# Will this change to a Trainium2 kernel pass its check?

The kernel runs 3 model parts in a row (qformer, siglip, santa) on the 8 cores of one Trainium2 chip. It is written with Tile and Bass and kept as a source tree under src/, which a build step joins into one file. The check builds it, runs it in the instruction-level simulator with the race detector on, and compares the outputs with a reference. The source before the change passes.

## The change

~~~diff
--- a/src/common/exchange.py
+++ b/src/common/exchange.py
@@ -31,6 +31,13 @@
             self.c.remote_dma(place(rank), given, remote_sem=self.sem[name], **self._to(arm, 0))
             if not rank:
                 self.c.wait_inc(self.sem[name], 4 * 16 + 4 * 8, acquire=[got])
+    def within_pair(self, name, got, given):
+        for arm in self.k.tc.SwitchCoreId([POOL], n=128):
+            rank = arm.logical % 8
+            e = rank % 2
+            for h in (1 - e, e):
+                self.c.remote_dma(got[:, e, :], given[h][:], remote_sem=self.sem[name], **self._to(arm, rank - e + h))
+        self.c.wait_inc(self.sem[name], 2 * 16, acquire=[got[:]])
     def on_first(self, engine):
         for arm in self.k.tc.SwitchCoreId([engine], n=128):
             if not arm.logical % 8:
--- a/src/common/norm.py
+++ b/src/common/norm.py
@@ -25,13 +25,12 @@
     if callable(x):
         near, total = view(norm.near, own), x
         dve.wait(*ready)
-        pe.wait(dve.did(total(near)))
+        ready = [dve.did(total(near))]
         x, a = total(None)
         dve.wait(dve.did(a))
-    else:
-        pe.wait(*ready)
     if fill:
         fill.pop(0)(s)
+    pe.wait(*ready)
     a = pe.did(chain(nc, mean, [(ones[:], near[:, j, :]) for j in [*range(own), *range(twice)]]))
     dve.wait(a)
     centered = dve.did(nc.vector.scalar_tensor_tensor(cen, over(mean, own), -1.0 / (128 * n), x, ALU.mult, ALU.add))
@@ -57,4 +56,6 @@
     dve.wait(a, g)
     for lo, hi in zip(cuts, cuts[1:]):
         emit(lo, hi, out[:, lo:hi, :], over(rstd, hi - lo))
+    if fill:
+        fill.pop(0)(s)
 
--- a/src/common/setup.py
+++ b/src/common/setup.py
@@ -35,6 +35,7 @@
         s.pool.settle()
         s.pool.did(nc.gpsimd.memset(k.stack4.raw[:], 0.0))
     k.act_pid = act.partition_id()
+    qformer_load.memory(k, p, k.stream)
     qformer_load.norm_vectors(k, k.stack2)
     more_vectors(k, "vectors2", act, k.stack2)
 def more_vectors(k, name, queue, stack, extra=()):
--- a/src/main.py
+++ b/src/main.py
@@ -2,7 +2,9 @@
 ALL = ("core_a", "core_b", "hbm")
 def input_shard_spec():
     cols, rows, vec = (None, ALL), (ALL, None), (ALL,)
-    spec = {"qformer_mem": rows, "qformer_w_up": cols, "qformer_b_up": vec, "qformer_w_down": rows}
+    spec = {"qformer_w_up": cols, "qformer_b_up": vec, "qformer_w_down": rows}
+    pairs = ("core_a", "core_b")
+    spec |= {"qformer_mem": ("hbm", None), "qformer_w_ck": (None, pairs), "qformer_w_cv": (None, pairs), "qformer_b_ck": (pairs,), "qformer_b_cv": (pairs,)}
     for n in ("q", "k", "v"):
         spec |= {"siglip_w_" + n: cols, "siglip_b_" + n: vec}
     past = (ALL, None, None, None)
--- a/src/qformer/cross_attention.py
+++ b/src/qformer/cross_attention.py
@@ -12,8 +12,8 @@
     a = s.pe.did(chain(k.nc, ps, [(p.w_cq[:, j, :], p.x[0].block(j)) for j in range(6)]))
     heads.queries(k, s, p, ps, a, lambda lo, hi: p.b_cq.col(0, lo, hi), 1)
 def run(k, s, p):
-    kT = p.kT[:].rearrange("p r c -> p (r c)")
+    kT, v = (t[:].rearrange("p e r -> p (e r)") for t in (p.kT, p.v))
     units = [(p.qz[:, u, :], kT, []) for u in range(3)]
-    a = attend(k, s, units, 8, (heads.whole(lambda t: p.v[:, t, :]), []), SCALE, CROSS, k.attn.views(3, 8), heads.finish(k, s, p))
+    a = attend(k, s, units, 8, (heads.whole(lambda t: v[:, 128 * t : 128 * t + 128]), []), SCALE, CROSS, k.attn.views(3, 8), heads.finish(k, s, p))
     s.hand(p.mix_give, a)
 
--- a/src/qformer/layer.py
+++ b/src/qformer/layer.py
@@ -12,33 +12,32 @@
         inputs.turn_x(k, s, p)
     with Section(k, "q_self") as s:
         work = self_attention.project(k, s, p)
-        self_attention.run(k, s, p, work, lambda s: memory.turn(k, s, p))
+        self_attention.run(k, s, p, work)
     k.x.scatter("mix0", p.mix_got[0][:], p.mix_give[:])
 def first_out(k, p):
     with Section(k, "q_keys") as s:
-        memory.keys_out(k, s, p, 0, memory.keys(k, s, p, 0, range(4)))
+        memory.turn(k, s, p)
         inputs.turn_own(k, s, p, 3, k.stack2.turn(k, s, 4))
+        memory.keys(k, s, p, 0, 4)
     with Section(k, "q_out0") as s:
         ps, a = project(k, s, lambda c: p.w_o[:, c, :], lambda c: p.mix_got[0][:, c, :], 8, 6, 0)
         marks = []
-        def rest(s):
-            memory.keys(k, s, p, 1, (0,), 9, 11)
-            marks.append(memory.keys(k, s, p, 1, (1, 2, 3)))
-        fill = [lambda s: memory.keys(k, s, p, 1, (0,), 0, 3), lambda s: memory.keys(k, s, p, 1, (0,), 3, 9), rest]
+        fill = [lambda s: memory.keys(k, s, p, 4, 6), lambda s: memory.keys(k, s, p, 6, 8)]
+        fill += [lambda s: marks.append(memory.keys(k, s, p, 8, 11)), lambda s: memory.keys_out(k, s, p, 1, marks[0])]
         residual.close(k, s, p, ps, (a,), ("q_g_a", "q_b_a", None), fill)
-        memory.keys_out(k, s, p, 1, marks[-1])
+        memory.keys_out(k, s, p, 0, marks[0])
     p.x[0].send(k)
-    k.x.scatter("k", p.kT[:], p.k_give[:])
+    k.x.within_pair("k", p.kT, p.k_give)
 def cross_queries(k, p):
     with Section(k, "q_cross_q") as s:
-        memory.values(k, s, p, 0)
-        memory.values(k, s, p, 1)
-        s.hand(p.v_give, (s.act, s.act.n))
+        memory.values(k, s, p)
+        for give in p.v_give:
+            s.hand(give, (s.act, s.act.n), (s.dve, s.dve.n))
         cross_attention.queries(k, s, p)
-        s.dve.wait(k.stack3.turn(k, s, 4))
+        s.dve.wait(k.stack3.turn(k, s, 1))
         s.dve.did(k.nc.vector.tensor_tensor(p.xb[:], p.xb[:], k.wide("q_b_co", 32), ALU.add))
         warm(k, 6)
-    k.x.scatter("v", p.v[:], p.v_give[:])
+    k.x.within_pair("v", p.v, p.v_give)
 def cross_half(k, p):
     with Section(k, "q_cross") as s:
         s.act.touch(k.attn.pT, k.attn.recip)
--- a/src/qformer/load.py
+++ b/src/qformer/load.py
@@ -1,5 +1,4 @@
 from concourse import bass
-from src.common.stream import RUN
 def own_columns(pid):
     return bass.ds(pid // 2 * 192 + pid % 2 * 64, 128)
 def blocks(k, name):
@@ -15,6 +14,8 @@
 def norm_vectors(k, stack):
     for n in ("b_o", "g_a", "b_a"):
         stack.add("q_" + n, k.ins["qformer_" + n][:], 6)
+    for h in range(2):
+        stack.add(f"q_b_ck{h}", k.ins["qformer_b_ck"][64 * h : 64 * h + 128], 1)
     stack.add("q_b_cq", k.ins["qformer_b_cq"][own_columns(k.act_pid)], 1)
     return stack.parts
 def later_vectors(k, stack):
@@ -25,21 +26,19 @@
     own = own_columns(k.pid)
     parts = [(t, t[:], blocks(k, n)[:, :, own]) for n, t in (("w_k", p.w_k), ("w_q", p.w_q), ("w_v", p.w_v))]
     return [*parts, (p.row_v, p.row_v[:], k.ins["qformer_b_v"][own].unsqueeze(0))]
-def half(k, st, name, pair, i, run=RUN):
-    st.load(pair[i], (pair[i][:], blocks(k, name)[:, :, 384 * i : 384 * i + 384]), run=run)
+def memory(k, p, st):
+    src = k.ins["qformer_mem"].rearrange("(t p) f -> p t f", p=128)
+    for t, cols in zip(p.mem_nat, (slice(0, 768), slice(768, 1408))):
+        st.load(t, (t[:], src[:, :, cols]), queue=k.nc.scalar)
 def first(k, p, st):
     x = k.ins["qformer_x"]
-    row = lambda name: k.ins["qformer_" + name][:].unsqueeze(0)
-    st.load(p.mem_nat, (p.mem_nat[:], k.ins["qformer_mem"][:, :]))
-    st.load(p.rows, (p.rows[:, 0:768], row("b_ck")), (p.rows[:, 768:1536], row("b_cv")))
-    half(k, st, "w_ck", p.w_ck, 0)
+    st.load(p.w_ck, (p.w_ck[:], blocks(k, "w_ck")))
     st.load(p.x_own, (p.x_own[0:12, :], x[bass.ds(k.pid * 12, 12), :]), (p.x_own[12:32, :], x[bass.ds(k.pid * 20 + 96, 20), :]))
     out_weights(k, "w_o", p.w_o, st)
-    half(k, st, "w_ck", p.w_ck, 1)
-    half(k, st, "w_cv", p.w_cv, 0, run=128)
 def cross(k, p, st):
+    st.load(p.w_cv, (p.w_cv[:], blocks(k, "w_cv")))
+    st.load(p.row_cv, (p.row_cv[:], k.ins["qformer_b_cv"][:].unsqueeze(0)))
     st.load(p.w_cq, (p.w_cq[:], blocks(k, "w_cq")[:, :, own_columns(k.pid)]))
-    half(k, st, "w_cv", p.w_cv, 1)
 def out_weights(k, name, t, st):
     src = k.ins["qformer_" + name].rearrange("(j r) c -> r j c", r=192)
     st.load(t, *[(t[:, e::2, :], src[64 * e : 64 * e + 128, :, :]) for e in range(2)])
--- a/src/qformer/memory.py
+++ b/src/qformer/memory.py
@@ -1,36 +1,53 @@
+from concourse import mybir
 from src.common.matmul import chain
 from src.common.turn import turn_blocks
-from src.common.warm import BANK
-from src.qformer.plan import MEMORY
-def starts(c):
-    return c // 2 * 192 + c % 2 * 64
+from src.qformer.plan import KEYS, TURN, VALUES
+ALU = mybir.AluOpType
+ACT = mybir.ActivationFunctionType
 def turn(k, s, p):
-    for bank, (lo, hi) in ((MEMORY[0], (0, 8)), (BANK, (8, 11))):
-        ps, ins = turn_blocks(k, [p.mem_nat[:, 128 * j : 128 * j + 128] for j in range(lo, hi)], bank, 128)
+    freed = []
+    for g, lo in enumerate(range(0, 11, 2)):
+        hi = min(lo + 2, 11)
+        nat, first = (p.mem_nat[0], 0) if hi <= 6 else (p.mem_nat[1], 6)
+        if g >= len(TURN):
+            s.pe.wait(freed[g - len(TURN)])
+        views = [nat[:, t, 128 * (j - first) : 128 * (j - first) + 128] for j in range(lo, hi) for t in range(4)]
+        ps, ins = turn_blocks(k, views, TURN[g % len(TURN)], 128)
         a = s.pe.did(ins)
-        s.dve.wait(a)
-        s.dve.did(k.nc.vector.tensor_copy(p.memT[:, lo:hi, :], ps))
-def keys(k, s, p, b, tiles, lo=0, hi=11):
-    nc, ps = k.nc, k.arena.bank(MEMORY[b])
-    for t in tiles:
-        at, here = starts(4 * b + t), ps[:, 128 * t : 128 * t + 128]
-        w, col = p.w_ck[at // 384], at % 384
-        ins = chain(nc, here, [(w[:, j, col : col + 128], p.memT[:, j, :]) for j in range(lo, hi)], start=lo == 0, stop=False)
-        if hi == 11:
-            ins = nc.tensor.matmul(here, lhsT=p.rows[:, at : 128 + at], rhs=k.consts.ones[0:1, :], start=False, stop=True)
+        line, copy = (s.dve, k.nc.vector.tensor_copy) if g % 2 else (s.act, k.nc.scalar.copy)
+        line.wait(a)
+        freed.append(line.did(copy(p.memT[:, lo:hi, :].rearrange("p j (t r) -> p (j t) r", r=128), ps)))
+    s.pe.wait(*freed[-2:])
+    for bank, mark in zip(TURN, [*freed[4:6], *freed[2:4]]):
+        s.hand(bank, mark)
+def keys(k, s, p, lo, hi):
+    for j in range(lo, hi):
+        for h in range(2):
+            ins = k.nc.tensor.matmul(k.arena.bank(KEYS[h]), lhsT=p.w_ck[:, j, 64 * h : 64 * h + 128], rhs=p.memT[:, j, :], start=j == 0, stop=j == 10)
     return s.pe.did(ins)
-def keys_out(k, s, p, b, ready):
-    s.act.wait(ready)
-    ps = k.arena.bank(MEMORY[b])
-    a = s.act.did(k.nc.scalar.copy(p.k_give[:, 4 * b : 4 * b + 4, :], ps.rearrange("p (s r) -> p s r", r=128)))
-    s.hand(MEMORY[b], a)
-def values(k, s, p, b):
+def keys_out(k, s, p, h, ready):
+    ps, bias, give = k.arena.bank(KEYS[h]), k.col(f"q_b_ck{h}"), p.k_give[h]
+    line = (s.act, s.dve)[h]
+    line.wait(ready)
+    if h:
+        a = line.did(k.nc.vector.tensor_scalar(give[:], ps, bias, None, ALU.add))
+    else:
+        a = line.did(k.nc.scalar.activation(give[:], ps, ACT.Identity, bias=bias))
+    s.hand(KEYS[h], a)
+    s.hand(give, a)
+def values(k, s, p):
     nc = k.nc
-    ps = k.arena.bank(MEMORY[b])[:, 0:384]
-    chain(nc, ps, [(p.memT[:, j, :], p.w_cv[b][:, j, :]) for j in range(11)], stop=False)
-    a = s.pe.did(nc.tensor.matmul(ps, lhsT=k.consts.ones[0:1, :], rhs=p.rows[:, 768 + 384 * b : 1152 + 384 * b], start=False, stop=True))
-    give = p.v_give[:].rearrange("p (j e) c -> p j e c", e=2)
-    s.act.wait(a)
-    for e in range(2):
-        s.act.did(nc.scalar.copy(give[:, 2 * b : 2 * b + 2, e, :], ps.rearrange("p (j c) -> p j c", c=192)[:, :, 64 * e : 64 * e + 128]))
+    for b, bank in enumerate(VALUES):
+        ps = k.arena.bank(bank)[:, 0:384].rearrange("p (t c) -> p t c", c=192)
+        for t in range(2):
+            at = 128 * (2 * b + t)
+            chain(nc, ps[:, t, :], [(p.memT[:, j, at : at + 128], p.w_cv[:, j, :]) for j in range(11)], stop=False)
+            ins = nc.tensor.matmul(ps[:, t, :], lhsT=k.consts.ones[0:1, :], rhs=p.row_cv[:], start=False, stop=True)
+        a = s.pe.did(ins)
+        line, copy = (s.dve, nc.vector.tensor_copy) if b else (s.act, nc.scalar.copy)
+        line.wait(a)
+        for h in range(2):
+            out = p.v_give[h][:, 256 * b : 256 * b + 256].rearrange("p (t c) -> p t c", c=128)
+            a = line.did(copy(out, ps[:, :, 64 * h : 64 * h + 128]))
+        s.hand(bank, a)
 
--- a/src/qformer/plan.py
+++ b/src/qformer/plan.py
@@ -4,35 +4,36 @@
 from src.common.halves import Gathered, Scattered
 SELF = Rings(rows=(0, 1), shifted=(2, 3), sums=(5,), outputs=(4,))
 CROSS = Rings(rows=(0, 1), shifted=(2, 3), sums=(5,), outputs=(4, 6))
-MEMORY = (6, 5)
+TURN = (6, 7, 0, 1)
+KEYS, VALUES = (6, 5), (0, 4)
 CUTS = (0, 3, 6)
 class Plan:
     def __init__(self, m):
         p = m.early.put
+        self.w_q, self.w_k, self.w_v, self.w_cq = (p(n, [128, 6, 128], BF) for n in ("w_q", "w_k", "w_v", "w_cq"))
         self.x_nat = [p("x_nat0", [96, 768], BF), p("x_nat1", [80, 768], BF), p("x_nat2", [80, 768], BF)]
         self.x_own = p("x_own", [32, 768], BF)
-        self.mem_nat = p("mem_nat", [128, 1408], BF)
-        self.w_ck, self.w_cv = ([p(f"{n}{half}", [128, 11, 384], BF) for half in (0, 1)] for n in ("w_ck", "w_cv"))
+        self.mem_nat = [p("mem_nat0", [128, 4, 768], BF), p("mem_nat1", [128, 4, 640], BF)]
+        self.w_ck, self.w_cv = (p(n, [128, 11, 192], BF) for n in ("w_ck", "w_cv"))
+        self.memT = p("memT", [128, 11, 512], BF)
         p = m.outs.put
         self.w_o, self.w_co = (p(n, [128, 8, 768], BF) for n in ("w_o", "w_co"))
         p = m.kept.put
         self.y0T = p("y0T", [128, 6, 32], BF)
         self.y0 = p("y0", [32, 768], BF)
         p = m.work.put
-        self.w_q, self.w_k, self.w_v, self.w_cq = (p(n, [128, 6, 128], BF) for n in ("w_q", "w_k", "w_v", "w_cq"))
         self.w_up = p("w_up", [128, 6, 384], BF)
         self.w_down = p("w_down", [128, 3, 768], BF)
         self.xT = p("xT", [128, 6, 256], BF)
-        self.memT = p("memT", [128, 11, 128], BF)
-        self.row_v, self.rows = p("q_row_v", [1, 128], BF), p("q_rows", [1, 768 * 2], BF)
+        self.row_v, self.row_cv = p("q_row_v", [1, 128], BF), p("q_row_cv", [1, 192], BF)
         self.masked_bias = p("masked_bias", [128, 2], F32)
         self.b_cq, self.b_up = Carried(p, "c_b_cq", 1), Carried(p, "c_b_up", 3)
         self.qz = p("qz", [128, 3, 128], BF)
-        self.kT = p("kT", [128, 8, 128], BF)
-        self.v = p("v", [128, 8, 128], BF)
+        self.kT = p("kT", [128, 2, 512], BF)
+        self.v = p("v", [128, 2, 4 * 128], BF)
         self.kT_self = p("kT_self", [128, 256], BF)
         self.v_self = p("v_self", [128, 2, 128], BF)
-        self.k_give, self.v_give = p("k_give", [128, 8, 128], BF), p("v_give", [128, 8, 128], BF)
+        self.k_give, self.v_give = ([p(f"{n}_give{h}", [128, 512], BF) for h in range(2)] for n in "kv")
         self.mix_give = p("mix_give", [128, 8, 32], BF)
         self.mix_got = [p(f"mix_got{n}", [128, 8, 32], BF) for n in (0, 1)]
         self.xb = p("xb", [128, 6, 32], F32)
--- a/src/qformer/self_attention.py
+++ b/src/qformer/self_attention.py
@@ -13,6 +13,7 @@
     m = pe.did(chain(nc, kps, [(p.w_k[:, j, :], p.xT[:, j, :]) for j in range(6)]))
     n = pe.did(chain(nc, qps, [(p.w_q[:, j, :], p.xT[:, j, :]) for j in range(6)]))
     turned = k.stack.turn(k, s, 6)
+    s.hand(6, turned)
     for line in (act, s.dve, s.pool):
         line.wait(turned)
     act.wait(m)
@@ -28,13 +29,12 @@
             act.wait(m)
             made.append(act.did(nc.scalar.copy(p.v_self[:], vps)))
     return keys, units, values, made
-def run(k, s, p, work, beside):
+def run(k, s, p, work):
     keys, units, values, made = work
     values(0)
     units = [(p.qz[:, u, :], p.kT_self[:], [keys, *units[u]]) for u in range(3)]
     groups = heads.whole(lambda t: p.v_self[:, t, :])
-    nothing = lambda s: None
-    fill = [nothing, lambda s: values(1), nothing, beside]
+    fill = [lambda s: None, lambda s: values(1)]
     a = attend(k, s, units, 2, (groups, made), SCALE, SELF, k.attn.views(3, 2), heads.finish(k, s, p), fill)
     s.hand(p.mix_give, a)
 
--- a/src/schedule.py
+++ b/src/schedule.py
@@ -24,7 +24,7 @@
 class Memory:
     def __init__(self, a):
         self.kept = a.region("kept", 25 * 1024)
-        self.early = a.region("early", 42752)
+        self.early = a.region("early", 43520)
         self.outs = a.region("outs", 24576)
         self.siglip = a.region("siglip", 29120)
         self.siglip_out = a.region("siglip_out", 20736)
@@ -38,7 +38,7 @@
         put = m.kept.put
         self.sems = {n: tc.alloc_semaphore("line_" + n) for n in ("pe", "act", "dve", "pool")}
         self.consts, self.norm, self.attn = Consts(self, put), Norm(put), Scratch(put)
-        self.stack, self.stack2, self.stack3, self.stack4 = (Stack(put, f"stack{i}", n) for i, n in enumerate((3, 19, 39, 100)))
+        self.stack, self.stack2, self.stack3, self.stack4 = (Stack(put, f"stack{i}", n) for i, n in enumerate((3, 21, 39, 100)))
         columns = Columns(self.stack, self.stack2, self.stack3, self.stack4)
         self.col, self.wide, self.cols, self.col16 = columns.col, columns.wide, columns.cols, columns.col16
         self.stream, self.warm = Stream(self), Warm(put, BF)
~~~

## Review

The change moves tiles between regions, rebuilds the memory path and adds the exchange within_pair. In which order does src/schedule.py run the stages up to cross_queries, and where does it place the regions early, outs, work and kept?

~~~text
$ cat -n src/schedule.py | sed -n '1,80p'
1	from src.common.arena import BF, Arena
2	from src.common.attend import Scratch
3	from src.common.consts import Consts
4	from src.common.exchange import SP, Exchanges
5	from src.common.lines import Section
6	from src.common.norm import Norm
7	from src.common.rows_out import natural, store
8	from src.common.setup import more_vectors, setup
9	from src.common.stream import Stream
10	from src.common.warm import Warm
11	from src.common.vectors import Columns, Stack
12	from src.qformer import layer as qformer
13	from src.qformer import load as qformer_load
14	from src.qformer.plan import Plan as QformerPlan
15	from src.santa import layer as santa
16	from src.santa import load as santa_load
17	from src.santa import residual as santa_residual
18	from src.santa.plan import Plan as SantaPlan
19	from src.siglip import layer as siglip
20	from src.siglip import load as siglip_load
21	from src.siglip import residual as siglip_residual
22	from src.siglip.pack import pack
23	from src.siglip.plan import Plan as SiglipPlan
24	class Memory:
25	    def __init__(self, a):
26	        self.kept = a.region("kept", 25 * 1024)
27	        self.early = a.region("early", 42752)
28	        self.outs = a.region("outs", 24576)
29	        self.siglip = a.region("siglip", 29120)
30	        self.siglip_out = a.region("siglip_out", 20736)
31	        self.work = a.region("work", 62 * 1024)
32	        self.last = self.work.again(36 * 1024)
33	class State:
34	    def __init__(self, tc, ins, outs):
35	        self.tc, self.nc, self.ins, self.outs = tc, tc.nc, ins, outs
36	        self.arena = Arena(self.nc)
37	        self.memory = m = Memory(self.arena)
38	        put = m.kept.put
39	        self.sems = {n: tc.alloc_semaphore("line_" + n) for n in ("pe", "act", "dve", "pool")}
40	        self.consts, self.norm, self.attn = Consts(self, put), Norm(put), Scratch(put)
41	        self.stack, self.stack2, self.stack3, self.stack4 = (Stack(put, f"stack{i}", n) for i, n in enumerate((3, 19, 39, 100)))
42	        columns = Columns(self.stack, self.stack2, self.stack3, self.stack4)
43	        self.col, self.wide, self.cols, self.col16 = columns.col, columns.wide, columns.cols, columns.col16
44	        self.stream, self.warm = Stream(self), Warm(put, BF)
45	        self.y0_all = self.nc.dram_tensor("y0_all", [8, 32, 768], BF)
46	        self.y1_all = self.nc.dram_tensor("y1_all", [8, 32, 1152], BF)
47	        self.v_rows = self.nc.dram_tensor("v_rows", [12, 128], BF)
48	        self.w_rest = self.nc.dram_tensor("w_rest", [128, 1152], BF)
49	def between(k, p, s):
50	    with Section(k, "q_end") as sec:
51	        a = qformer.close(k, sec, p)
52	        siglip_residual.enter(k, sec, s, p.y0T, a)
53	    s.x[0].send(k)
54	def last(k, s, t):
55	    with Section(k, "s_end") as sec:
56	        santa_residual.enter(k, sec, t, s.y1T, siglip.close(k, sec, s))
57	    t.h.send(k)
58	    k.x.scatter("t_res", t.res_got[:], t.res_give[:].rearrange("p (s f) -> p s f", s=8))
59	def run(tc, ins, outs):
60	    k = State(tc, ins, outs)
61	    m, st = k.memory, k.stream
62	    p, s, t = QformerPlan(m), SiglipPlan(m), SantaPlan(m)
63	    with tc.manual_schedule():
64	        halves = [*p.x, p.y, *s.x, s.y, t.h]
65	        names = ["k", "v", "mix0", "mix1", "y0", "s_mix", "y1", "t_res", "t_q", "t_mix", "t_y", *[n for h in halves for n in h.names()]]
66	        k.x = Exchanges(k, names, [*p.shared(), *s.shared(), *t.shared(), k.y0_all, k.y1_all])
67	        setup(k, p)
68	        qformer_load.first(k, p, st)
69	        qformer.self_half(k, p)
70	        st.after(p.mix_got[0])
71	        qformer_load.cross(k, p, st)
72	        qformer_load.later_vectors(k, k.stack3)
73	        more_vectors(k, "vectors3", k.nc.sync, k.stack3)
74	        qformer.first_out(k, p)
75	        extra = [*siglip_load.vectors(k, k.stack4), *santa_load.vectors(k, t, k.stack4)]
76	        more_vectors(k, "vectors4", k.nc.sync, k.stack4, extra)
77	        siglip_load.out_rest(k, st)
78	        qformer.cross_queries(k, p)
79	        st.after(p.v)
80	        qformer_load.late(k, p, st)
~~~

Lines 59 to 80 of src/schedule.py gave the order up to cross_queries, and lines 26 to 32 placed the regions. Reuse by address was not fully shown. What follows line 80, and which tiles of later plans are loaded there?

~~~text
$ cat -n src/schedule.py | sed -n '80,128p'
80	        qformer_load.late(k, p, st)
81	        santa_load.loads(k, t, st, ("w_k",))
82	        qformer.cross_half(k, p)
83	        st.after(p.mix_got[1])
84	        qformer_load.ffn_weights(k, p, st)
85	        qformer.second_out(k, p)
86	        st.after(p.x[1].all[1])
87	        siglip_load.loads(k, s, st)
88	        siglip_load.up_rest(k, s, st)
89	        qformer.ffn(k, p)
90	        pack(k, s)
91	        st.after(p.y.got[1])
92	        siglip_load.out_weights(k, s, st, slice(0, 4))
93	        siglip_load.down_rest(k, s, st)
94	        between(k, p, s)
95	        st.after(s.x[0].all[1])
96	        siglip_load.out_weights(k, s, st, slice(4, 8))
97	        siglip_load.up_weights(k, s, st)
98	        siglip.attention(k, s)
99	        natural(k, "y0_rows", p.y0T, p.y0, 6, (3,))
100	        st.after(s.mix_got)
101	        siglip_load.down_weights(k, s, st)
102	        santa_load.loads(k, t, st, ("w_v",))
103	        siglip.out(k, s)
104	        st.after(s.x[1].all[1])
105	        santa_load.cache(k, "k_past", t.k_nat, st)
106	        for i in range(2):
107	            santa_load.half(k, st, "w_q", t.w_q, i)
108	        k.x.to_first("y0", k.y0_all[:, :, :], lambda r: k.y0_all[r], p.y0[:], behind=s.x[1].all[1])
109	        siglip.ffn(k, s)
110	        santa.turn_keys(k, t)
111	        st.after(s.y.got[1])
112	        santa_load.cache(k, "v_past", t.v_nat, st)
113	        last(k, s, t)
114	        st.after(t.h.all[1])
115	        for i in range(2):
116	            santa_load.half(k, st, "w_o", t.w_o, i)
117	        santa.new_tokens(k, t)
118	        santa.queries_half(k, t)
119	        natural(k, "y1_rows", s.y1T, s.y1, 9, (6, 7))
120	        k.x.to_first("y1", k.y1_all[:, :, :], lambda r: k.y1_all[r], s.y1[:], behind=t.q_got)
121	        santa.attention_half(k, t)
122	        for _ in k.x.on_first(SP):
123	            store(k, k.outs[0], k.y0_all)
124	            store(k, k.outs[1], k.y1_all)
125	        santa.out_half(k, t)
126	        for _ in k.x.on_first(SP):
127	            santa.store(k, t, outs[2])
128	        k.x.close()
~~~

Line 62 of src/schedule.py builds SiglipPlan and SantaPlan, imported at lines 23 and 18, over the same memory as QformerPlan. Which tiles does src/siglip/plan.py place over early, and which over work?

~~~text
$ cat -n src/siglip/plan.py | sed -n '1,34p'
1	from src.common.arena import BF, F32
2	from src.common.attend import Rings
3	from src.common.carry import Carried
4	from src.common.halves import Gathered, Scattered
5	CUTS = (0, 5, 9)
6	ATTEND = Rings(rows=(0, 1, 7), shifted=(2, 3), sums=(5,), outputs=(6, 4))
7	class Plan:
8	    def __init__(self, m):
9	        p = m.siglip.put
10	        self.w_qkv = p("s_w_qkv", [128, 9, 4, 108], BF)
11	        self.w_up = p("s_w_up", [128, 9, 512], BF)
12	        self.w_down = p("s_w_down", [128, 4, 1152], BF)
13	        p = m.early.again(24576).put
14	        self.w_raw = [p(f"s_raw_{n}", [128, 9, 144], BF) for n in ("q", "k", "v")]
15	        self.up_rest, self.down_rest = p("s_up_rest", [128, 9, 208], BF), p("s_down_rest", [104, 2, 1152], BF)
16	        p = m.siglip_out.put
17	        self.w_o = [p("s_w_o0", [128, 4, 1152], BF), p("s_w_o1", [128, 5, 1152], BF)]
18	        p = m.kept.put
19	        self.y1T = p("s_y1T", [128, 9, 32], BF)
20	        self.y1 = p("s_y1", [32, 1152], BF)
21	        p = m.work.again().put
22	        x0 = Gathered(p, "s_x0", CUTS, 32)
23	        self.x = [x0, Gathered(p, "s_x1", CUTS, 32, x0.give)]
24	        self.mix_got = p("s_mix_got", [128, 9, 32], BF)
25	        self.b_pack, self.b_up, self.b_rest = Carried(p, "c_s_pack", 4), Carried(p, "c_s_up", 4), Carried(p, "c_s_rest", 2)
26	        self.qk = p("s_qk", [108, 4, 256], BF)
27	        self.v = p("s_v", [128, 2, 144], BF)
28	        self.mix_give, self.ext_give = p("s_mix_give", [128, 8, 32], BF), p("s_ext_give", [40, 8, 32], BF)
29	        self.r = p("s_r", [128, 9, 32], F32)
30	        self.xb = p("s_xb", [128, 9, 32], F32)
31	        self.hid, self.hid_rest = p("s_hid", [128, 4, 256], BF), p("s_hid_rest", [104, 2, 32], BF)
32	        self.y = Scattered(p, "s_y", (0, 6, 9))
33	    def shared(self):
34	        return [*self.x[0].all, *self.x[1].all, self.mix_got, *self.y.got]
~~~

src/siglip/plan.py takes early again from byte 24576 at line 13 and work again at line 21. The new early tiles now lie under some of these. Which tiles does src/santa/plan.py place there, and how large are they?

~~~text
$ cat -n src/santa/plan.py | sed -n '1,26p'
1	from src.common.arena import BF
2	from src.common.carry import Carried
3	from src.common.halves import Gathered
4	CUTS = (0, 8, 16)
5	class Plan:
6	    def __init__(self, m):
7	        p = m.early.again().put
8	        self.w_k, self.w_v = p("t_w_k", [128, 16, 128], BF), p("t_w_v", [128, 16, 128], BF)
9	        self.w_q, self.w_o = ([p(f"t_{n}{i}", [128, 8, 256], BF) for i in range(2)] for n in ("w_q", "w_o"))
10	        p = m.kept.put
11	        self.rows = p("t_rows", [1, 128 + 256], BF)
12	        p = m.outs.again().put
13	        self.k_nat, self.v_nat = p("t_k_nat", [80, 12, 4, 128], BF), p("t_v_nat", [81, 12, 4, 128], BF)
14	        p = m.last.put
15	        self.kT = p("t_kT", [128, 12 * 321 + 48], BF)
16	        self.res_give, self.res_got = p("t_res_give", [128, 16 * 12], BF), p("t_res_got", [128, 8, 24], BF)
17	        self.h = Gathered(p, "t_h", CUTS, 12)
18	        self.q_give, self.q_got = p("t_q_give", [128, 8, 24], BF), p("t_q_got", [128, 16, 24], BF)
19	        self.b_q, self.h_own = Carried(p, "c_t_q", 2), p("t_h_own", [128, 16, 12], BF)
20	        self.v_new = p("t_v_new", [12, 128], BF)
21	        self.pT = p("t_pT", [81, 4, 192], BF)
22	        self.diag = p("t_diag", [128, 3, 64], BF)
23	        self.mix_give, self.mix_all = p("t_mix_give", [128, 192], BF), p("t_mix_all", [128, 11, 192], BF)
24	        self.y, self.y_all = p("t_y", [96, 256], BF), p("t_y_all", [96, 8, 256], BF)
25	    def shared(self):
26	        return [self.res_got, *self.h.all, self.q_got, self.mix_all, self.y_all]
~~~

The new within_pair leans on helpers of src/common/exchange.py. How does _to address a peer?

~~~text
$ cat -n src/common/exchange.py | sed -n '1,41p'
1	from concourse import mybir
2	from concourse.replica_groups import get_cc_xor_peer_info
3	ALL = [list(range(8))]
4	POOL, SP = mybir.EngineType.Pool, mybir.EngineType.SP
5	class Exchanges:
6	    def __init__(self, k, names, shared):
7	        self.k = k
8	        self.manager = k.tc.collective(replica_groups=ALL, shared_outs=[t[:] for t in shared], sems=len(names))
9	        self.c = self.manager.__enter__()
10	        self.sem = dict(zip(names, self.c.sems))
11	    def _send(self, name, got, given, **pattern):
12	        inc = self.c.remote_dma_broadcast_einops(got, given, remote_sem=self.sem[name], **pattern)
13	        self.c.wait_inc(self.sem[name], inc, acquire=[got])
14	    def scatter_heads(self, name, got, given, rest):
15	        inc = self.c.remote_dma_broadcast_einops(got[:, 0:8, :], given[:], remote_sem=self.sem[name], rearrange="R p S f -> S p R f")
16	        for h in range(2):
17	            out, src = got[64 * h : 64 * h + 64, 8, :], rest[32 * h : 32 * h + 8, :, :]
18	            inc += self.c.remote_dma_broadcast_einops(out, src, remote_sem=self.sem[name], rearrange="R p S f -> S (R p) f")
19	        self.c.wait_inc(self.sem[name], inc, acquire=[got[:]])
20	    def gather(self, name, got, given):
21	        self._send(name, got, given, repeat="R p f -> S p R f")
22	    def _to(self, arm, rank):
23	        peer = get_cc_xor_peer_info(arm.logical, arm.logical % 8 ^ rank, node_id_4=arm.node_id_4)
24	        return dict(pid=peer.peer_pid, routing_id=peer.peer_routing_id, dma_engine_mask=peer.peer_dma_mask)
25	    def to_first(self, name, got, place, given, behind=None):
26	        gpsimd = self.k.nc.gpsimd
27	        if behind is not None:
28	            gpsimd.keepalive_nop([gpsimd.lower_ap(behind[:])])
29	        for arm in self.k.tc.SwitchCoreId([POOL], n=128):
30	            rank = arm.logical % 8
31	            self.c.remote_dma(place(rank), given, remote_sem=self.sem[name], **self._to(arm, 0))
32	            if not rank:
33	                self.c.wait_inc(self.sem[name], 4 * 16 + 4 * 8, acquire=[got])
34	    def on_first(self, engine):
35	        for arm in self.k.tc.SwitchCoreId([engine], n=128):
36	            if not arm.logical % 8:
37	                yield
38	    def scatter(self, name, got, given):
39	        self._send(name, got, given, rearrange="R p S f -> S p R f")
40	    def close(self):
41	        self.manager.__exit__(None, None, None)
~~~

src/common/exchange.py line 33 waits 4*16 + 4*8 for eight senders, so the step of a sender depends on its peer mask. The hazards are the 2*16 count of within_pair, the early bytes under the w_raw and t_w tiles, the PSUM banks 0, 1 and 4 to 7, and the sharding. How do hand and Section in src/common/lines.py order tiles and banks?

~~~text
$ cat -n src/common/lines.py | sed -n '1,49p'
1	import re
2	class Line:
3	    def __init__(self, engine, sem):
4	        self.engine, self.sem, self.n = engine, sem, 0
5	    def did(self, ins):
6	        ins.then_inc(self.sem, 1)
7	        self.n += 1
8	        return self, self.n
9	    def wait(self, *marks):
10	        for line, n in marks:
11	            self.engine.wait_ge(line.sem, n)
12	    def touch(self, *places):
13	        for place in places:
14	            first = [slice(0, 1)] * (len(place.shape) - 1) + [slice(0, 2)]
15	            self.did(self.engine.memzero(place[tuple(first)]))
16	        self.settle()
17	    def settle(self):
18	        if self.n:
19	            self.engine.wait_ge(self.sem, self.n)
20	class Section:
21	    def __init__(self, k, name):
22	        self.k, self.name, self.done, self.handed = k, name, {}, set()
23	        nc = k.nc
24	        engines = {"pe": nc.tensor, "act": nc.scalar, "dve": nc.vector, "pool": nc.gpsimd}
25	        self.pe, self.act, self.dve, self.pool = (Line(e, k.sems[n]) for n, e in engines.items())
26	        self.lines = self.pe, self.act, self.dve, self.pool
27	    def hand(self, tensor, *marks):
28	        tensor = self.k.arena.psum[tensor] if isinstance(tensor, int) else tensor
29	        for line, n in marks:
30	            self.done.setdefault((line.sem, n), []).append(tensor[:])
31	        self.handed.add(tensor.name)
32	    def counted(self, sem, total, *tensors):
33	        self.done[(sem, total)] = [t[:] for t in tensors]
34	        self.handed.update(t.name for t in tensors)
35	    def __enter__(self):
36	        self.guard = self.k.tc.tile_critical(name=self.name, done=self.done)
37	        self.guard.__enter__()
38	        return self
39	    def __exit__(self, kind, value, trace):
40	        if kind is None:
41	            tensors = self.k.arena.tensors
42	            for line in self.lines:
43	                if not line.n:
44	                    continue
45	                body = " ".join(str(i) for i in self.k.nc.cur_bb.bb.instructions if str(i.engine) == str(line.engine.engine))
46	                named = dict.fromkeys(re.findall(r"sym_ap\(([^)]*)\)", body))
47	                rest = [tensors[n][:] for n in named if n in tensors and n not in self.handed]
48	                self.done.setdefault((line.sem, line.n), []).extend(rest)
49	        return self.guard.__exit__(kind, value, trace)
~~~

src/common/lines.py lines 27 to 31 and 47 showed that hand frees a tensor at given marks and drops it from the end marks of the section. So the marks handed for banks 6, 7, 0 and 1 replace the end marks of the section for these banks. In q_out0 the fills carry keys and marks[0], so the number of pops decides. How often does src/common/norm.py pop fill, and where are its waits?

~~~text
$ cat -n src/common/norm.py | sed -n '1,59p'
1	from concourse import mybir
2	from src.common.arena import BF, F32
3	from src.common.matmul import chain
4	ALU = mybir.AluOpType
5	ACT = mybir.ActivationFunctionType
6	class Norm:
7	    def __init__(self, put):
8	        self.cen, self.out, self.sq = put("n_cen", [128, 288], F32), put("n_out", [128, 288], F32), put("n_sq", [128, 288], BF)
9	        self.near, self.rstd = put("n_near", [128, 288], BF), put("n_rstd", [128, 32], F32)
10	def total(k, ps, xb, r):
11	    def make(view):
12	        out = r[:] if view is None else view
13	        ins = k.nc.vector.tensor_tensor(out, ps, xb[:], ALU.add)
14	        return (out, ins) if view is None else ins
15	    return make
16	def layer_norm(k, s, x, ready, own, twice, width, eps, gain, bank, cuts, emit, fill=()):
17	    nc, norm, ones = k.nc, k.norm, k.consts.ones
18	    pe, act, dve, pool = s.pe, s.act, s.dve, s.pool
19	    n = own + twice
20	    view = lambda t, m: t[:, 0 : m * width].rearrange("p (j t) -> p j t", t=width)
21	    over = lambda ap, m: ap.unsqueeze(1).broadcast_to([128, m, width])
22	    cen, sq, out, rstd = view(norm.cen, own), view(norm.sq, own), view(norm.out, n), norm.rstd[:, 0:width]
23	    mean, var = (k.arena.bank(b)[:, 0:width] for b in (bank, bank + 1))
24	    fill, near = list(fill), x
25	    if callable(x):
26	        near, total = view(norm.near, own), x
27	        dve.wait(*ready)
28	        pe.wait(dve.did(total(near)))
29	        x, a = total(None)
30	        dve.wait(dve.did(a))
31	    else:
32	        pe.wait(*ready)
33	    if fill:
34	        fill.pop(0)(s)
35	    a = pe.did(chain(nc, mean, [(ones[:], near[:, j, :]) for j in [*range(own), *range(twice)]]))
36	    dve.wait(a)
37	    centered = dve.did(nc.vector.scalar_tensor_tensor(cen, over(mean, own), -1.0 / (128 * n), x, ALU.mult, ALU.add))
38	    pool.wait(centered)
39	    g = pool.did(nc.gpsimd.tensor_tensor(out[:, 0:own, :], cen, gain(0, own), ALU.mult))
40	    if twice:
41	        pool.settle()
42	        g = pool.did(nc.gpsimd.tensor_tensor(out[:, own:n, :], cen[:, 0:twice, :], gain(own, n), ALU.mult))
43	    dve.settle()
44	    a = dve.did(nc.vector.tensor_tensor(sq, cen, cen, ALU.mult))
45	    if fill:
46	        fill.pop(0)(s)
47	    pe.wait(a)
48	    a = pe.did(chain(nc, var, [(ones[:], sq[:, j, :]) for j in [*range(own), *range(twice)]]))
49	    act.wait(a)
50	    a = act.did(nc.scalar.activation(rstd, var, ACT.Ln, scale=1.0 / (128 * n), bias=k.consts.eps(eps)))
51	    s.hand(bank, centered)
52	    s.hand(bank + 1, a)
53	    act.wait(a)
54	    a = act.did(nc.scalar.activation(rstd, rstd, ACT.Exp, scale=-0.5))
55	    if fill:
56	        fill.pop(0)(s)
57	    dve.wait(a, g)
58	    for lo, hi in zip(cuts, cuts[1:]):
59	        emit(lo, hi, out[:, lo:hi, :], over(rstd, hi - lo))
~~~

src/common/norm.py lines 34, 46 and 56 pop three fills and the change adds a fourth, which matches the four fills of q_out0. The increments of within_pair are still open. Where does lib/concourse define remote_dma, wait_inc and get_cc_xor_peer_info?

~~~text
$ grep -rnE 'def (remote_dma|wait_inc|get_cc_xor_peer_info|remote_dma_broadcast_einops|collective|SwitchCoreId)\b|peer_dma_mask|dma_engine_mask' lib/concourse
(library or docs, not printed)
~~~

The grep pointed to lib/concourse/replica_groups.py lines 536 and 551 for the peer record and its mask. Does the mask of the pair partner carry 16 engines or 8, which decides the 2*16 wait?

~~~text
$ cat -n lib/concourse/replica_groups.py | sed -n '526,604p'
(library or docs, not printed)
~~~

In lib/concourse/replica_groups.py get_cc_xor_peer_info takes the mask at line 563 from get_dma_mask_from_physical, and the docstring of get_hbm_peer gives 0xFFFF for the HBM peer, which is on one chip and one SE with the core and has its pnc ^ 1. What does lib/concourse say of such a partner?

~~~text
$ grep -rnE '-A22 def get_dma_mask_from_physical|def get_dma_mask_from_physical|def logical_to_physical_core_id|def ultra_logical_to_physical_nc|def remote_dma|def _?wait_inc|LOGICAL_TO_PHYS|_L2P|same.SE|pnc // 4|pnc \^' lib/concourse
(library or docs, not printed)
~~~

The grep pointed to lib/concourse/tile.py lines 727 and 1108 for wait_inc and remote_dma, and kernels/custom_comms/rdh_reducescatter.py lines 639 and 910 comment on core^1 as the HBM peer, of one rid and one SE (line 910: on trn2), hence likely 16 each. within_pair calls wait_inc after the arms. What does lib/concourse/tile.py ask of a call of wait_inc?

~~~text
$ cat -n lib/concourse/tile.py | sed -n '720,790p'
(library or docs, not printed)
~~~

In lib/concourse/tile.py, lines 766 and 767 ask that wait_inc be called after the core's own transfers of the set it announces; within_pair calls it after its arms. The banks of cross queries are still open. Which bank does queries in src/qformer/cross_attention.py take beside values in 0 and 4 and stack3 in 1?

~~~text
$ cat -n src/qformer/cross_attention.py | sed -n '1,18p'
1	from src.common.attend import attend
2	from src.common.matmul import chain
3	from src.qformer import heads
4	from src.qformer.config import SCALE
5	from src.qformer.plan import CROSS
6	def queries(k, s, p):
7	    a = p.b_cq.make(k, s, lambda j, i: p.w_cq[:, j, :], 6, "q_b_a", [(0, 1, 128, "q_b_cq", 0)], 2)
8	    for line in (s.dve, s.act, s.pool):
9	        line.wait(a)
10	    s.act.wait(heads.mask_bias(k, s, p, p.b_cq.col(0), 1))
11	    ps = k.arena.bank(3)[:, 0:256]
12	    a = s.pe.did(chain(k.nc, ps, [(p.w_cq[:, j, :], p.x[0].block(j)) for j in range(6)]))
13	    heads.queries(k, s, p, ps, a, lambda lo, hi: p.b_cq.col(0, lo, hi), 1)
14	def run(k, s, p):
15	    kT = p.kT[:].rearrange("p r c -> p (r c)")
16	    units = [(p.qz[:, u, :], kT, []) for u in range(3)]
17	    a = attend(k, s, units, 8, (heads.whole(lambda t: p.v[:, t, :]), []), SCALE, CROSS, k.attn.views(3, 8), heads.finish(k, s, p))
18	    s.hand(p.mix_give, a)
~~~

queries takes bank 2 at line 7 and bank 3 at line 11 of src/qformer/cross_attention.py, apart from values 0 and 4 and stack3 bank 1. The placement and bank hazards are closed on the printed lines; the core numbering and the mesh order stay likely. Does the check agree that the changed kernel passes?

## Verdict

1. The change halves memory rows over the pair, exchanges keys and values with within_pair, moves w_q to w_cq and memT into early, and moves norm waits and fills.
2. Space: early holds 6144+4608+1536+6144+5120+8448+11264 = 43264 of 43520 bytes. t_w_k covers bytes 0 to 4096, above w_q, w_k and w_v, read in q_self before the p.v gate. s_raw starts at 24576, loaded behind x[1].all[1], after q_cross_q read w_cv and memT.
3. Banks: turn hands 6, 7, 0 and 1 at their last copies; PE waits for freed[4] and freed[5] before keys reuse bank 6. values use 0 and 4, stack3 1, queries 2 and 3.
4. Fills: norm now pops four; marks[0] is appended by the third and read by the fourth and by keys_out(0).
5. The heaviest risk is the 2*16 count. The partner likely shares the SE, so each send likely gives 16, and the sum would match; the logical mapping was not read.
6. Still open, weighed as likely harmless: mesh order of hbm as the minor axis.

Forecast: passes.

## The check

~~~text
tile_stack_qformer_siglip_santa.py: 45 modules, 1561 lines
Relative error of output 0 in the simulator: 3.476e-03
Relative error of output 1 in the simulator: 4.519e-03
Relative error of output 2 in the simulator: 5.263e-03
1 passed
~~~

## What the pass rests on

The check answered that the changed kernel passes. In q_keys, turn_own and a stack turn stand between memory.turn and keys, which reuses bank 6. Does src/qformer/inputs.py make PE wait on Activation there, which would cover the wait on freed[4] in memory.turn?

~~~text
$ cat -n src/qformer/inputs.py | sed -n '1,17p'
1	from concourse import mybir
2	from src.common.turn import turn_blocks
3	ALU = mybir.AluOpType
4	def turn_x(k, s, p):
5	    nc = k.nc
6	    xT = p.xT[:].rearrange("p j (c i) -> p j c i", i=32)
7	    for g, (rows, tokens, slots) in enumerate(((96, slice(0, 12), slice(0, 8)), (80, slice(12, 32), slice(0, 4)), (80, slice(12, 32), slice(4, 8)))):
8	        ps, ins = turn_blocks(k, [p.x_nat[g][:, 128 * j : 128 * j + 128] for j in range(6)], g, rows)
9	        a = s.pe.did(ins)
10	        s.dve.wait(a)
11	        a = s.dve.did(nc.vector.tensor_copy(xT[:, :, slots, tokens], ps.rearrange("p j (c i) -> p j c i", c=slots.stop - slots.start)))
12	    s.hand(p.xT, a)
13	def turn_own(k, s, p, bank, vectors):
14	    ps, ins = turn_blocks(k, [p.x_own[:, 128 * j : 128 * j + 128] for j in range(6)], bank, 32)
15	    a = s.pe.did(ins)
16	    s.dve.wait(a, vectors)
17	    return s.dve.did(k.nc.vector.tensor_tensor(p.xb[:], ps, k.wide("q_b_o", 32), ALU.add))
~~~

Which lines of src/qformer/memory.py order the bank 6 copy with the first keys matmul?

~~~text
$ cat -n src/qformer/memory.py | sed -n '1,40p'
1	from concourse import mybir
2	from src.common.matmul import chain
3	from src.common.turn import turn_blocks
4	from src.qformer.plan import KEYS, TURN, VALUES
5	ALU = mybir.AluOpType
6	ACT = mybir.ActivationFunctionType
7	def turn(k, s, p):
8	    freed = []
9	    for g, lo in enumerate(range(0, 11, 2)):
10	        hi = min(lo + 2, 11)
11	        nat, first = (p.mem_nat[0], 0) if hi <= 6 else (p.mem_nat[1], 6)
12	        if g >= len(TURN):
13	            s.pe.wait(freed[g - len(TURN)])
14	        views = [nat[:, t, 128 * (j - first) : 128 * (j - first) + 128] for j in range(lo, hi) for t in range(4)]
15	        ps, ins = turn_blocks(k, views, TURN[g % len(TURN)], 128)
16	        a = s.pe.did(ins)
17	        line, copy = (s.dve, k.nc.vector.tensor_copy) if g % 2 else (s.act, k.nc.scalar.copy)
18	        line.wait(a)
19	        freed.append(line.did(copy(p.memT[:, lo:hi, :].rearrange("p j (t r) -> p (j t) r", r=128), ps)))
20	    s.pe.wait(*freed[-2:])
21	    for bank, mark in zip(TURN, [*freed[4:6], *freed[2:4]]):
22	        s.hand(bank, mark)
23	def keys(k, s, p, lo, hi):
24	    for j in range(lo, hi):
25	        for h in range(2):
26	            ins = k.nc.tensor.matmul(k.arena.bank(KEYS[h]), lhsT=p.w_ck[:, j, 64 * h : 64 * h + 128], rhs=p.memT[:, j, :], start=j == 0, stop=j == 10)
27	    return s.pe.did(ins)
28	def keys_out(k, s, p, h, ready):
29	    ps, bias, give = k.arena.bank(KEYS[h]), k.col(f"q_b_ck{h}"), p.k_give[h]
30	    line = (s.act, s.dve)[h]
31	    line.wait(ready)
32	    if h:
33	        a = line.did(k.nc.vector.tensor_scalar(give[:], ps, bias, None, ALU.add))
34	    else:
35	        a = line.did(k.nc.scalar.activation(give[:], ps, ACT.Identity, bias=bias))
36	    s.hand(KEYS[h], a)
37	    s.hand(give, a)
38	def values(k, s, p):
39	    nc = k.nc
40	    for b, bank in enumerate(VALUES):
~~~

Lines 13 to 17 of src/qformer/inputs.py make DVE wait and give PE no wait on Activation, and line 20 of src/qformer/memory.py makes PE wait for freed[4] before line 26 restarts bank 6. Does the check name a race on bank 6 when line 20 is gone?

Line 20 of src/qformer/memory.py makes PE wait for freed[4], the Activation copy of group 4 out of bank 6, and for freed[5], the DVE copy out of bank 7. Line 26 then starts the keys in KEYS[0], which is bank 6. The blocks of memT for j 0 to 3 come from groups 0 and 1, already awaited at line 13. Without line 20 the first keys matmul can overwrite bank 6 while Activation still reads it, so the race detector should stop the run on bank 6.

~~~diff
--- a/src/qformer/memory.py
+++ b/src/qformer/memory.py
@@ -17,7 +17,6 @@
         line, copy = (s.dve, k.nc.vector.tensor_copy) if g % 2 else (s.act, k.nc.scalar.copy)
         line.wait(a)
         freed.append(line.did(copy(p.memT[:, lo:hi, :].rearrange("p j (t r) -> p (j t) r", r=128), ps)))
-    s.pe.wait(*freed[-2:])
     for bank, mark in zip(TURN, [*freed[4:6], *freed[2:4]]):
         s.hand(bank, mark)
 def keys(k, s, p, lo, hi):
~~~

The build should succeed and the run should stop with a PsumBankConflict on PSUM bank 6, between the Activation copy of group 4 in q_keys and the first PE keys matmul of line 26.

~~~text
tile_stack_qformer_siglip_santa.py: 45 modules, 1560 lines
E   concourse.bass_interp.WorkerRaceCondition: Worker process crashed during simulation: 1 (exit code 1), 2 (exit code 1), 3 (exit code 1), 4 (exit code 1), 5 (exit code 1), 6 (exit code 1), 7 (exit code 1), 8 (exit code 1)
E   Worker 1 raised bass_rust.PsumBankConflict: PSUM bank conflict (core 0): Activation READ(bank6) and the earlier PE WRITE(bank6) both use PSUM bank 6, partitions 0-31, and nothing orders them: the earlier instruction is PE instruction #126 and engine Activation is only synchronized with PE instructions through #114. Two engines may not access one 2048-byte PSUM bank within the same 32-partition quadrant at the same time, reads included and whether or not their bytes overlap (here partitions 0-127 on PE and 0-127 on Activation): the bank is one single-ported RAM per partition and the hardware does not arbitrate. On trn2 the NEFF runs to completion and NRT reports TRAINIUM_NC_ERROR_TYPE_PSUM_COLLISION (NRT_EXEC_COMPLETED_WITH_ERR, code 1004), a colliding read can return corrupted data and a colliding Activation or DVE write is mostly dropped; measured for every pairing of a PE write, an Activation read or write and a DVE read or write in one block, clean across quadrants and across banks. Order the two with a semaphore wait, or put them on different banks. (neuron-cc's scheduler fen
E   Prior Instruction I-585 :  PE Matmult wait:S[ring4]>=32 out=[dt.float32@bank6_set:[[512, 128], [1, 512]]] in=[dt.bfloat16@timed_kernel/memT_132_set:[[5632, 128], [1, 512]], dt.bfloat16@timed_kernel/w_ck_130_set:[[2112, 128], [1, 128]]] start_tensor_calc=True stop_tensor_calc=False tile_size=(128, 128) tile_position=(0, 0)  layer=timed_kernel
E   Current Instruction I-564 : ACT TensorCopy wait:S[line_pe]>=25 out=[dt.bfloat16@timed_kernel/memT_132_set+4096:[[5632, 128], [1, 1024]]] in=[dt.bfloat16@bank6_set:[[1024, 128], [1, 1024]]]  update:S[line_act]++1 layer=timed_kernel
E   Prior WRITE AP: PhysicalAccessPattern(ap=[[512, 128], [1, 512]], offset=0, dtype=dt.float32, dynamic_ap_info=None, memref='bank6', memsetref='bank6_set', shape_register=None, bass_ap=None)
E   Current READ AP: PhysicalAccessPattern(ap=[[1024, 128], [1, 1024]], offset=0, dtype=dt.bfloat16, dynamic_ap_info=None, memref='bank6', memsetref='bank6_set', shape_register=None, bass_ap=None)
E   Prior Instruction Traceback:
E     File "test_sim_stack_qformer_siglip_santa.py", line 1161, in test_tile_stack_qformer_siglip_santa
E       _rtest()
E     File "test_sim_stack_qformer_siglip_santa.py", line 867, in test_tile_stack_qformer_siglip_santa
E       _ret = tile_stack_qformer_siglip_santa_kernel(tc, ins, outs)
E     File "src/main.py:14, in tile_stack_qformer_siglip_santa_kernel
E       schedule__run(tc, ins, outs)
E     File "src/schedule.py:74, in schedule__run
E       qformer_layer__first_out(k, p)
E     File "src/qformer/layer.py:21, in qformer_layer__first_out
E       qformer_memory__keys(k, s, p, 0, 4)
E     File "src/qformer/memory.py:25, in qformer_memory__keys
E       ins = k.nc.tensor.matmul(k.arena.bank(qformer_plan__KEYS[h]), lhsT=p.w_ck[:, j, 64 * h : 64 * h + 128], rhs=p.memT[:, j, :], start=j == 0, stop=j == 10)
E   Current Instruction Traceback:
E     File "test_sim_stack_qformer_siglip_santa.py", line 1161, in test_tile_stack_qformer_siglip_santa
E       _rtest()
E     File "test_sim_stack_qformer_siglip_santa.py", line 867, in test_tile_stack_qformer_siglip_santa
E       _ret = tile_stack_qformer_siglip_santa_kernel(tc, ins, outs)
E     File "src/main.py:14, in tile_stack_qformer_siglip_santa_kernel
E       schedule__run(tc, ins, outs)
E     File "src/schedule.py:74, in schedule__run
E       qformer_layer__first_out(k, p)
E     File "src/qformer/layer.py:19, in qformer_layer__first_out
E       qformer_memory__turn(k, s, p)
E     File "src/qformer/memory.py:19, in qformer_memory__turn
E       freed.append(line.did(copy(p.memT[:, lo:hi, :].rearrange("p j (t r) -> p (j t) r", r=128), ps)))
E   (The other workers' errors are in this exception's `raised`, and on stderr.)
1 failed
~~~

## Why

The verdict held. In src/qformer/memory.py, turn sends six groups through four PSUM banks, so group 4 returns to bank 6, which Activation copies into memT. The first matmul of keys then restarts bank 6. Line 20 makes PE wait for freed[4] and freed[5] beforehand, and the check passed. Without that line, all eight workers crashed; the printed error, worker 1's PsumBankConflict, set Activation's read of bank 6 against PE's first keys matmul. The try removed both waits together, so it does not separate freed[4] from freed[5]; nor do the runs isolate the 2*16 count or the new tile placement.

To carry away: in these runs, PE's refill of bank 6 held where the preceding copy was ordered ahead of it, and failed where nothing ordered the two.

Read before the verdict: src/schedule.py:1-80, src/schedule.py:80-128, src/siglip/plan.py:1-34, src/santa/plan.py:1-26, src/common/exchange.py:1-41, src/common/lines.py:1-49, src/common/norm.py:1-59, lib/concourse/replica_groups.py:526-604, lib/concourse/tile.py:720-790, src/qformer/cross_attention.py:1-18.
